# Will this change to a Trainium2 kernel pass its check?

The kernel runs 3 model parts in a row (tinyllama, hgrn, minicpm2) on the 8 cores of one Trainium2 chip. It is written with Tile and Bass and kept as a source tree under src/, which a build step joins into one file. The check builds it, runs it in the instruction-level simulator with the race detector on, and compares the outputs with a reference. The source before the change passes.

## The change

~~~diff
--- a/src/schedule.py
+++ b/src/schedule.py
@@ -33,36 +33,46 @@
 def prompt(cx, t, h, m):
     three = range(3)
     projects, attends, outputs, x1s, ins, outs, t.ends = ([f(cx, t, i) for i in three] for f in (t_project.project, t_attend.attend, t_output.output, t_output.finish, t_in.ffn_in, t_out.ffn_out, t_out.finish))
+    entries = [t_entry.entry(cx, t, i) for i in three]
+    cx.stream.advance()
+    t_weights.rotary(cx, t.p)
     t.vectors.clear()
-    cx.stream.advance()
     cx.consts.identity(t.gains.load, cx.consts.load_masks)
     cx.exchange.open()
     t.own.load()
     t_weights.own_columns(cx, t.p)
     t.gains.turn()
-    t_entry.entry(cx, t, 0)
+    run(entries[0])
     x, here = cx.stream.get("x0")
     warm(cx, 8, x[:, 0:512], here)
     cx.stream.free("x0", *t.x_read[0], cx.pe.now())
     cx.consts.shape_mask()
     t_weights.shape_rotary(cx, t.p)
-    step(projects[0])
-    t_entry.entry(cx, t, 1)
+    step(projects[0], projects[0])
+    keep_warm(cx, 7)
     run(projects[0])
-    step(attends[0], projects[1], attends[0])
-    t_entry.entry(cx, t, 2)
+    keep_warm(cx, 2)
+    step(attends[0])
+    step(entries[1])
+    step(attends[0])
+    keep_warm(cx, 2)
+    step(projects[1])
+    step(attends[0])
+    run(entries[1])
     cx.stream.free("x1", *t.x_read[1])
+    run(attends[0])
+    step(projects[1])
+    step(entries[2])
+    run(outputs[0], projects[1], entries[2])
     cx.stream.free("x2", *t.x_read[2])
-    run(projects[1], attends[0])
-    step(attends[1])
-    run(outputs[0])
-    step(projects[2], attends[1])
-    run(projects[2], attends[1])
+    step(projects[2], attends[1], projects[2], attends[1], attends[1])
+    run(projects[2])
     step(attends[2])
-    run(outputs[1])
+    run(attends[1], outputs[1])
     t.own.turn()
     step(attends[2], attends[2])
-    run(x1s[0], attends[2], outputs[2])
+    run(attends[2])
+    run(x1s[0], outputs[2])
     t_in.join_columns(cx, t)
     weave(ins[0], x1s[1], pause(5), x1s[2])
     t.vectors.load(t.vectors.cleared)
@@ -77,6 +87,9 @@
     run(outs[1])
     weave(outs[2], pause(1), t.ends[0])
     run(t.ends[1])
+def keep_warm(cx, count):
+    w, here = cx.stream.get("w_q")
+    warm(cx, count, w[:, 0:2, :].rearrange("p k n -> p (k n)"), here)
 def recurrence(cx, t, h):
     three = range(3)
     h.glu_done, h.trail_free = t.glu_done, [t.down[2]]
--- a/src/states.py
+++ b/src/states.py
@@ -30,8 +30,7 @@
     return t, h, m
 def order_of_loads(cx, t, h, ti, hi, mi):
     gate = lambda marks, i: Gate(lambda: marks.get(i))
-    x_qkv, wo_up, down = (lambda v: (v[:4], v[4:-3], v[-3:]))(t_weights.loads(cx, ti))
+    first, down = (lambda v: (v[:-3], v[-3:]))(t_weights.loads(cx, ti))
     hgrn, minicpm2 = h_weights.loads(hi), m_weights.loads(mi)
-    rotary = lambda: t_weights.rotary(cx, t.p)
-    return [*x_qkv, rotary, *wo_up, gate(t.x1all, 1), *down, *hgrn[:-1], gate(h.x1all, 0), hgrn[-1], *minicpm2]
+    return [*first, gate(t.x1all, 1), *down, *hgrn[:-1], gate(h.x1all, 0), hgrn[-1], *minicpm2]
 
--- a/src/tinyllama/attend.py
+++ b/src/tinyllama/attend.py
@@ -4,7 +4,11 @@
 PAIRS = ((0, 1), (2, 3))
 def attend(cx, s, i):
     nc, p, n = cx.nc, s.p, T * (i + 1)
-    ready = _softmax(cx, s, i, n)
+    weighed = _weigh(cx, s, i, n)
+    yield
+    ready = {}
+    for heads, rs, sm, end in weighed:
+        ready.update(zip(heads, normalize(cx, [p.p[:, h, 0:n] for h in heads], rs, sm, end)))
     yield
     turned = [_turned(cx, s, i, n, pair, [ready[h] for h in pair]) for pair in PAIRS]
     yield
@@ -19,11 +23,11 @@
     cx.arena.wide.give(out, end)
     s.attended[i] = m
     s.mixT[i] = end
-def _softmax(cx, s, i, n):
+def _weigh(cx, s, i, n):
     nc, p = cx.nc, s.p
     groups = ((0, 2), (1, 3)) if 2 * n <= 512 else ((0,), (1,), (2,), (3,))
     cols = p.soft_cols[:, 12 * i : 12 * i + 12]
-    ready, at = {}, 0
+    topped, weighed, at = [], [], 0
     for heads in groups:
         bank, free = cx.arena.wide.take()
         cx.hold(nc.tensor, *free, s.qkT[i], cx.consts.mask_ready)
@@ -35,12 +39,13 @@
             inst = nc.tensor.matmul(f[:, j, :], q, k, start=False, stop=True, skip_group_check=True)
         m = cx.pe.tick(inst)
         nm, sm, rs = (cols[:, 4 * c + at : 4 * c + at + len(heads)] for c in range(3))
-        top = tops(cx, f, nm, m)
+        topped.append((bank, heads, f, nm, sm, rs, tops(cx, f, nm, m)))
+        at += len(heads)
+    for bank, heads, f, nm, sm, rs, top in topped:
         end = exps(cx, [p.p[:, h, 0:n] for h in heads], f, nm, sm, top, *(s.p_read.get(h) for h in heads))
         cx.arena.wide.give(bank, end)
-        ready.update(zip(heads, normalize(cx, [p.p[:, h, 0:n] for h in heads], rs, sm, end)))
-        at += len(heads)
-    return ready
+        weighed.append((heads, rs, sm, end))
+    return weighed
 def _turned(cx, s, i, n, pair, ready):
     nc, p = cx.nc, s.p
     bank, free = cx.arena.small.take()
--- a/src/tinyllama/entry.py
+++ b/src/tinyllama/entry.py
@@ -15,6 +15,7 @@
         end = cx.dve.tick(nc.vector.tensor_tensor(p.hT[i][:, k0 : k0 + 8, :], bank.h.rearrange("p (k t) -> p k t", t=128), gain, ALU.mult))
         cx.arena.small.give(bank, end)
         s.hT[i].append(end)
+    yield
     ss, mean, r = (p.cols[:, 3 * i + j : 3 * i + j + 1] for j in range(3))
     squared = squares(cx, p.wide_junk[:], x[:], ss, here)
     s.r[i] = inverse_root(cx, r, mean, ss, D, squared)
--- a/src/tinyllama/project.py
+++ b/src/tinyllama/project.py
@@ -14,6 +14,8 @@
         lo += width
         if i == 2:
             cx.stream.free(n, m)
+        if n == "w_q":
+            yield
     s.projected[i] = m
     heads = bank.f[:, 0 : QUERY + E].rearrange("p (h e) -> p h e", e=E)
     read, end = rotate(cx, rot[:, 0:5, :], heads, p.cos[:, i, :], p.sin[:, i, :], r, p.first[:], p.second[:], m, s.r[i], p.ready, s.turned.get(i - 2))
--- a/src/tinyllama/weights.py
+++ b/src/tinyllama/weights.py
@@ -46,7 +46,7 @@
 def rotary(cx, p):
     ins, sem = cx.inputs("tinyllama"), cx.tc.alloc_semaphore("tinyllama_rotary")
     for j, n in enumerate(("cos", "sin")):
-        cx.nc.sync.dma_start(out=p.cs[:, :, j, :], in_=ins[n].rearrange("(i p) e -> p i e", p=128)).then_inc(sem, 16)
+        cx.nc.gpsimd.dma_start(out=p.cs[:, :, j, :], in_=ins[n].rearrange("(i p) e -> p i e", p=128)).then_inc(sem, 16)
     p.cs_in = Mark(sem, 32)
 def shape_rotary(cx, p):
     dve = cx.nc.vector
~~~

## Review

The diff rewrites the order of steps in prompt() of src/schedule.py, turns entry into a generator and adds keep_warm. The question here: in what order did the old prompt issue its steps?

~~~text
$ cat -n src/schedule.py | sed -n '1,80p'
1	from src.common.context import Context
2	from src.common.order import at_gap, pause, run, step, weave
3	from src.common.pipes import warm
4	from src.hgrn import ffn_in as h_in, ffn_out as h_out, gates as h_gates, output as h_output, weights as h_weights
5	from src.minicpm2 import cache as m_cache, entry as m_entry, ffn as m_ffn, output as m_output, project as m_project
6	from src.minicpm2 import scores as m_scores, values as m_values, warm as m_warm, weights as m_weights
7	from src.states import states
8	from src.tinyllama import attend as t_attend, entry as t_entry, ffn_in as t_in, ffn_out as t_out, output as t_output
9	from src.tinyllama import project as t_project, weights as t_weights
10	def build(tc, ins, outs):
11	    cx = Context(tc, ins, outs)
12	    with cx.stack:
13	        t, h, m = states(cx)
14	        with cx.critical("prompt"):
15	            prompt(cx, t, h, m)
16	        with cx.critical("recurrence"):
17	            recurrence(cx, t, h)
18	            recurrence_feed_forward(cx, h)
19	            arrived(cx, t.p.mixed, t.rows)
20	        store(cx, outs[0], t.p.mixed)
21	        tc.no_sync_barrier()
22	        with cx.critical("decode_attention"):
23	            decode_attention(cx, h, m)
24	        with cx.critical("decode_hidden"):
25	            decode_hidden(cx, h, m)
26	        store(cx, outs[1], h.p.parts)
27	        tc.no_sync_barrier()
28	        with cx.critical("decode_last"):
29	            m_ffn.ffn_out(cx, m)
30	            cx.exchange.finish()
31	            arrived(cx, [m.p.y2all], [m.y2all])
32	        cx.nc.sync.dma_start(out=outs[2][:, :], in_=flat(m.p.y2all))
33	def prompt(cx, t, h, m):
34	    three = range(3)
35	    projects, attends, outputs, x1s, ins, outs, t.ends = ([f(cx, t, i) for i in three] for f in (t_project.project, t_attend.attend, t_output.output, t_output.finish, t_in.ffn_in, t_out.ffn_out, t_out.finish))
36	    t.vectors.clear()
37	    cx.stream.advance()
38	    cx.consts.identity(t.gains.load, cx.consts.load_masks)
39	    cx.exchange.open()
40	    t.own.load()
41	    t_weights.own_columns(cx, t.p)
42	    t.gains.turn()
43	    t_entry.entry(cx, t, 0)
44	    x, here = cx.stream.get("x0")
45	    warm(cx, 8, x[:, 0:512], here)
46	    cx.stream.free("x0", *t.x_read[0], cx.pe.now())
47	    cx.consts.shape_mask()
48	    t_weights.shape_rotary(cx, t.p)
49	    step(projects[0])
50	    t_entry.entry(cx, t, 1)
51	    run(projects[0])
52	    step(attends[0], projects[1], attends[0])
53	    t_entry.entry(cx, t, 2)
54	    cx.stream.free("x1", *t.x_read[1])
55	    cx.stream.free("x2", *t.x_read[2])
56	    run(projects[1], attends[0])
57	    step(attends[1])
58	    run(outputs[0])
59	    step(projects[2], attends[1])
60	    run(projects[2], attends[1])
61	    step(attends[2])
62	    run(outputs[1])
63	    t.own.turn()
64	    step(attends[2], attends[2])
65	    run(x1s[0], attends[2], outputs[2])
66	    t_in.join_columns(cx, t)
67	    weave(ins[0], x1s[1], pause(5), x1s[2])
68	    t.vectors.load(t.vectors.cleared)
69	    h_weights.bias(cx, h.p)
70	    m_weights.rotary(cx, m.p)
71	    run(ins[1])
72	    t.vectors.turn()
73	    h_weights.forget_bias(cx, h)
74	    m_weights.shape_rotary(cx, m.p)
75	    run(ins[2])
76	    run(outs[0])
77	    run(outs[1])
78	    weave(outs[2], pause(1), t.ends[0])
79	    run(t.ends[1])
80	def recurrence(cx, t, h):
~~~

The lines gave the old order (49-65: each attend(i) ran with a known interleaving), but not what run, step and warm do. The diff delays normalize past a yield and holds all banks of a _weigh call at once. The question: which arena banks does _weigh take per i, and what does _turned wait on?

~~~text
$ cat -n src/tinyllama/attend.py | sed -n '1,80p'
1	from src.common.softmax import exps, normalize, tops
2	from src.common.types import ACT
3	from src.tinyllama.config import HEADS, T
4	PAIRS = ((0, 1), (2, 3))
5	def attend(cx, s, i):
6	    nc, p, n = cx.nc, s.p, T * (i + 1)
7	    ready = _softmax(cx, s, i, n)
8	    yield
9	    turned = [_turned(cx, s, i, n, pair, [ready[h] for h in pair]) for pair in PAIRS]
10	    yield
11	    out, free = cx.arena.wide.take()
12	    cx.hold(nc.tensor, *free, *s.v.values())
13	    for pair, mark in zip(PAIRS, turned):
14	        m = _mix(cx, s, i, pair, out, mark)
15	        if pair is PAIRS[0]:
16	            yield
17	    cx.hold(nc.vector, m)
18	    end = cx.dve.tick(nc.vector.tensor_copy(p.mixT[i][:], out.f[:, 0:256]))
19	    cx.arena.wide.give(out, end)
20	    s.attended[i] = m
21	    s.mixT[i] = end
22	def _softmax(cx, s, i, n):
23	    nc, p = cx.nc, s.p
24	    groups = ((0, 2), (1, 3)) if 2 * n <= 512 else ((0,), (1,), (2,), (3,))
25	    cols = p.soft_cols[:, 12 * i : 12 * i + 12]
26	    ready, at = {}, 0
27	    for heads in groups:
28	        bank, free = cx.arena.wide.take()
29	        cx.hold(nc.tensor, *free, s.qkT[i], cx.consts.mask_ready)
30	        f = bank.f[:, 0 : n * len(heads)].rearrange("p (h n) -> p h n", n=n)
31	        nc.tensor.matmul(f[:, :, n - T : n], cx.consts.eye[:], cx.consts.mask[:].unsqueeze(1).to_broadcast([128, len(heads), T]), start=True, stop=False, skip_group_check=True)
32	        for j, h in enumerate(heads):
33	            lo = 64 * (h % 2)
34	            q, k = p.qkT[lo : lo + 64, h // 2, n - T : n], p.qkT[lo : lo + 64, 2, 0:n]
35	            inst = nc.tensor.matmul(f[:, j, :], q, k, start=False, stop=True, skip_group_check=True)
36	        m = cx.pe.tick(inst)
37	        nm, sm, rs = (cols[:, 4 * c + at : 4 * c + at + len(heads)] for c in range(3))
38	        top = tops(cx, f, nm, m)
39	        end = exps(cx, [p.p[:, h, 0:n] for h in heads], f, nm, sm, top, *(s.p_read.get(h) for h in heads))
40	        cx.arena.wide.give(bank, end)
41	        ready.update(zip(heads, normalize(cx, [p.p[:, h, 0:n] for h in heads], rs, sm, end)))
42	        at += len(heads)
43	    return ready
44	def _turned(cx, s, i, n, pair, ready):
45	    nc, p = cx.nc, s.p
46	    bank, free = cx.arena.small.take()
47	    cx.hold(nc.tensor, *free, *ready)
48	    for j, h in enumerate(pair):
49	        for b in range(i + 1):
50	            at = n * j + T * b
51	            inst = nc.tensor.transpose(bank.h[:, at : at + T], p.p[:, h, T * b : T * b + T], cx.consts.eye[:])
52	    m = cx.pe.tick(inst)
53	    s.p_read.update({h: m for h in pair})
54	    cx.hold(nc.scalar, m, *(s.pT_read.get(h) for h in pair))
55	    out = p.pT[:, pair[0] : pair[1] + 1, 0:n]
56	    end = cx.act.tick(nc.scalar.activation(out, bank.h[:, 0 : 2 * n].rearrange("p (h n) -> p h n", n=n), ACT.Copy))
57	    cx.arena.small.give(bank, end)
58	    return end
59	def _mix(cx, s, i, pair, out, turned):
60	    nc, p = cx.nc, s.p
61	    cx.hold(nc.tensor, turned)
62	    for b in range(i + 1):
63	        for h in pair:
64	            lo, c = 64 * (h % 2), T * (h // 2)
65	            inst = nc.tensor.matmul(out.f[lo : lo + 64, c : c + T], p.v[:, b, :], p.pT[:, h, T * b : T * b + T], start=b == 0, stop=b == i)
66	    m = cx.pe.tick(inst)
67	    s.pT_read.update({h: m for h in pair})
68	    return m
~~~

Lines 24-40: i=0 and 1 take two wide banks, i=2 takes four, and the old code gave each back before the next take; p.p is guarded by p_read, set in _turned at line 53, so order matters. From the diff's new yield after w_q: what does project hold, take and record, and where does each step end?

~~~text
$ cat -n src/tinyllama/project.py | sed -n '1,60p'
1	from src.common.pipes import chain, turn
2	from src.common.rope import rotate
3	from src.common.types import ACT
4	from src.tinyllama.config import E, KEYS, QKV, QUERY, SCORE_SCALE, T
5	def project(cx, s, i):
6	    nc, p = cx.nc, s.p
7	    hT, r, rot = p.hT[i], p.cols[:, 3 * i + 2 : 3 * i + 3], p.rot[i % 2]
8	    bank, free = cx.arena.wide.take()
9	    lo, waits = 0, {0: [*free, s.hT[i][0]], 8: [s.hT[i][1]]}
10	    for n, width in (("w_q", QUERY), ("w_k", KEYS), ("w_v", KEYS)):
11	        w, here = cx.stream.get(n)
12	        waits[0].append(here)
13	        m = cx.pe.tick(chain(cx, bank.f[:, lo : lo + width], [(hT[:, k, :], w[:, k, :]) for k in range(16)], waits))
14	        lo += width
15	        if i == 2:
16	            cx.stream.free(n, m)
17	    s.projected[i] = m
18	    heads = bank.f[:, 0 : QUERY + E].rearrange("p (h e) -> p h e", e=E)
19	    read, end = rotate(cx, rot[:, 0:5, :], heads, p.cos[:, i, :], p.sin[:, i, :], r, p.first[:], p.second[:], m, s.r[i], p.ready, s.turned.get(i - 2))
20	    cx.hold(nc.vector, end)
21	    end = cx.dve.tick(nc.vector.tensor_copy(rot[:, 5, :], rot[:, 4, :]))
22	    cx.hold(nc.scalar, read)
23	    s.v[i] = cx.act.tick(nc.scalar.activation(p.v[:, i, :], bank.f[:, QUERY + E : QKV], ACT.Copy, scale=r))
24	    cx.arena.wide.give(bank, s.v[i])
25	    yield
26	    flat = rot[:].rearrange("p h e -> p (h e)")
27	    bank, m = turn(cx, [(lambda h, b=b: h[:, T * b : T * b + T], flat[:, 128 * b : 128 * b + 128]) for b in range(3)], end)
28	    s.turned[i] = m
29	    t = slice(T * i, T * i + T)
30	    blocks = bank.h[:, 0:384].rearrange("p (b t) -> p b t", t=T)
31	    cx.hold(nc.scalar, m)
32	    cx.act.tick(nc.scalar.activation(p.qkT[:, 0:2, t], blocks[:, 0:2, :], ACT.Copy, scale=SCORE_SCALE))
33	    s.qkT[i] = cx.act.tick(nc.scalar.activation(p.qkT[:, 2, t], blocks[:, 2, :], ACT.Copy))
34	    cx.arena.small.give(bank, s.qkT[i])
~~~

From the takes at attend.py lines 28 and 46 and the give at line 40: where under src/common do the arena, its take and give, the stream and tick lie?

~~~text
$ grep -rnE '^ *(def|class) |yield' src/common
src/common/norm.py:2:def squares(cx, junk, x, out, *after):
src/common/norm.py:6:def inverse_root(cx, out, mean, ss, width, *after):
src/common/norm.py:12:def gathered_root(cx, cols, every, slots, width, n, *after):
src/common/norm.py:19:def row(cx, out, scale, *after):
src/common/reduce.py:2:def groups_of(own, rest=0):
src/common/reduce.py:7:def send_partial(cx, name, stage, every, groups, lhs, weights, *after):
src/common/reduce.py:25:        yield
src/common/reduce.py:27:def add_parts(cx, every, rows, arrived):
src/common/arena.py:12:class Placed:
src/common/arena.py:13:    def __init__(self, arena, tensor):
src/common/arena.py:15:    def __getitem__(self, key):
src/common/arena.py:18:class Bank(Placed):
src/common/arena.py:21:class Ring:
src/common/arena.py:22:    def __init__(self, banks):
src/common/arena.py:24:    def take(self):
src/common/arena.py:26:    def give(self, bank, *marks):
src/common/arena.py:28:class Arena:
src/common/arena.py:29:    def __init__(self, nc, stack):
src/common/arena.py:40:    def tile(self, area, name, shape, dtype=BF16, at=None):
src/common/arena.py:47:    def reuse(self, area, at=0):
src/common/arena.py:49:def _product(xs):
src/common/stream.py:2:class Load:
src/common/stream.py:3:    def __init__(self, name, shape, pieces, calm=False):
src/common/stream.py:6:    def bytes(self):
src/common/stream.py:11:class Pad:
src/common/stream.py:12:    def __init__(self, size):
src/common/stream.py:14:class Gate:
src/common/stream.py:15:    def __init__(self, mark):
src/common/stream.py:17:class Stream:
src/common/stream.py:19:    def __init__(self, cx, loads):
src/common/stream.py:40:    def advance(self):
src/common/stream.py:61:    def _send(self, x, pieces, sem):
src/common/stream.py:71:    def _may_go(self, x):
src/common/stream.py:73:    def get(self, name):
src/common/stream.py:78:    def free(self, name, *marks):
src/common/order.py:3:class Progress:
src/common/order.py:4:    def __init__(self, cx, name):
src/common/order.py:6:    def tick(self, inst):
src/common/order.py:10:    def now(self):
src/common/order.py:12:class Holds:
(96 lines in all)
~~~

The project lines show steps ending after w_q, after rotate and after turn, with one wide bank held across the new yield. The listing places Ring and reuse in src/common/arena.py. The question: how many banks do wide and small hold, and what happens on a take from an empty ring?

~~~text
$ cat -n src/common/arena.py | sed -n '1,53p'
1	from src.common.types import BF16, F32, U8
2	AREAS = {
3	    "const": 7040,
4	    "ring": 121600,
5	    "early": 20128,
6	    "flow": 10368,
7	    "mix": 12288,
8	    "entry": 12416,
9	    "parts": 12288,
10	    "work": 16512,
11	}
12	class Placed:
13	    def __init__(self, arena, tensor):
14	        self.arena, self.tensor, self.name, self.shape = arena, tensor, tensor.name, tensor.shape
15	    def __getitem__(self, key):
16	        self.arena.touched[self.name] = self
17	        return self.tensor[key]
18	class Bank(Placed):
19	    f = property(lambda self: self[:])
20	    h = property(lambda self: self[:].bitcast(BF16))
21	class Ring:
22	    def __init__(self, banks):
23	        self.left = [(b, ()) for b in banks]
24	    def take(self):
25	        return self.left.pop(0)
26	    def give(self, bank, *marks):
27	        self.left.append((bank, marks))
28	class Arena:
29	    def __init__(self, nc, stack):
30	        self.nc, self.touched = nc, {}
31	        pad = -nc.sbuf_base % 32
32	        base = nc.sbuf_base + pad
33	        self.slab = stack.enter_context(nc.sbuf_tensor("arena", [128, pad + sum(AREAS.values())], U8))
34	        self.start, self.end, self.used = {}, {}, {}
35	        for name, size in AREAS.items():
36	            self.start[name], self.end[name], self.used[name] = base, base + size, base
37	            base += size
38	        self.banks = [Bank(self, stack.enter_context(nc.psum_tensor(f"bank{i}", [128, 512], F32))) for i in range(8)]
39	        self.small, self.wide = Ring(self.banks[0:2]), Ring(self.banks[2:8])
40	    def tile(self, area, name, shape, dtype=BF16, at=None):
41	        size = (4 if dtype == F32 else 2) * _product(shape[1:])
42	        offset = self.used[area] if at is None else self.start[area] + at
43	        assert offset + size <= self.end[area], f"{name}: {size} bytes at {offset - self.start[area]} of area {area}"
44	        if at is None:
45	            self.used[area] = -(-(offset + size) // 32) * 32
46	        return Placed(self, self.nc.alloc_sbuf_tensor_at(name, list(shape), dtype, offset=offset))
47	    def reuse(self, area, at=0):
48	        self.used[area] = self.start[area] + at
49	def _product(xs):
50	    n = 1
51	    for x in xs:
52	        n *= x
53	    return n
~~~

The earlier listing places Load, Gate and Stream in src/common/stream.py, and the diff moves rotary, the advance and the frees of x1 and x2. The question: on which queue are loads sent, when may a load reuse bytes, and what do get and free wait for?

~~~text
$ cat -n src/common/stream.py | sed -n '1,80p'
1	from src.common.order import Mark
2	class Load:
3	    def __init__(self, name, shape, pieces, calm=False):
4	        self.name, self.shape, self.pieces, self.calm = name, shape, pieces, calm
5	        self.after, self.freed, self.mark, self.tile = [], None, None, None
6	    def bytes(self):
7	        n = 2
8	        for x in self.shape[1:]:
9	            n *= x
10	        return -(-n // 32) * 32
11	class Pad:
12	    def __init__(self, size):
13	        self.size = size
14	class Gate:
15	    def __init__(self, mark):
16	        self.mark = mark
17	class Stream:
18	    SEMS = 14
19	    def __init__(self, cx, loads):
20	        self.cx, self.queue = cx, [x for x in loads if not isinstance(x, Pad)]
21	        self.loads = {x.name: x for x in loads if isinstance(x, Load)}
22	        self.sems = [cx.tc.alloc_semaphore(f"stream{k}") for k in range(self.SEMS)]
23	        self.calm_sems = [cx.tc.alloc_semaphore(f"calm{k}") for k in range(2)]
24	        self.counts, self.sent = {}, 0
25	        size = cx.arena.end["ring"] - cx.arena.start["ring"]
26	        head, live = 0, []
27	        for x in loads:
28	            if isinstance(x, Pad):
29	                head += x.size
30	            if not isinstance(x, Load):
31	                continue
32	            if head + x.bytes() > size:
33	                head = 0
34	            lo, hi = head, head + x.bytes()
35	            x.after = [y for a, b, y in live if a < hi and lo < b]
36	            left = [(a, min(b, lo), y) for a, b, y in live if a < lo] + [(max(a, hi), b, y) for a, b, y in live if b > hi]
37	            live = left + [(lo, hi, x)]
38	            x.tile = cx.arena.tile("ring", x.name, x.shape, at=lo)
39	            head = hi
40	    def advance(self):
41	        cx, nc = self.cx, self.cx.nc
42	        while self.queue and self._may_go(self.queue[0]):
43	            x = self.queue.pop(0)
44	            if isinstance(x, Gate):
45	                cx.hold(nc.sync, x.mark())
46	                continue
47	            if callable(x):
48	                x()
49	                continue
50	            if not x.pieces:
51	                x.mark = [m for y in x.after for m in y.freed]
52	                continue
53	            for y in x.after:
54	                cx.hold(nc.sync, *y.freed)
55	            if x.calm:
56	                for n, piece in enumerate(x.pieces):
57	                    x.mark = [x.mark[-1] if n else None, self._send(x, [piece], self.calm_sems[n % 2])]
58	            else:
59	                self.sent += 1
60	                x.mark = self._send(x, x.pieces, self.sems[self.sent % self.SEMS])
61	    def _send(self, x, pieces, sem):
62	        sp, count = self.cx.nc.sync, self.counts.get(sem.name, 0)
63	        if count:
64	            self.cx.hold(sp, Mark(sem, count))
65	        for part, source in pieces:
66	            source = source(sp) if callable(source) else source
67	            sp.dma_start(out=part(x.tile), in_=source).then_inc(sem, 16)
68	            count += 16
69	        self.counts[sem.name] = count
70	        return Mark(sem, count)
71	    def _may_go(self, x):
72	        return x.mark() is not None if isinstance(x, Gate) else callable(x) or all(y.freed is not None for y in x.after)
73	    def get(self, name):
74	        self.advance()
75	        x = self.loads[name]
76	        assert x.mark is not None, f"{name} has not been sent for"
77	        return x.tile, x.mark
78	    def free(self, name, *marks):
79	        self.loads[name].freed = marks
80	        self.advance()
~~~

From the diff's hunk in entry.py, which adds a yield before the squares: which marks does entry record before and after that yield, and is x_read complete when prompt() frees x0, x1 and x2?

~~~text
$ cat -n src/tinyllama/entry.py | sed -n '1,40p'
1	from src.common.norm import inverse_root, squares
2	from src.common.pipes import turn
3	from src.common.types import ALU
4	from src.tinyllama.config import D, STEP
5	def entry(cx, s, i):
6	    nc, p = cx.nc, s.p
7	    x, here = cx.stream.get(f"x{i}")
8	    s.hT[i] = []
9	    for half in range(2):
10	        k0 = 8 * half
11	        cols = [512 * (k // STEP) + k % STEP for k in range(k0, k0 + 8)]
12	        bank, m = turn(cx, [(lambda h, k=k: h[:, 128 * k : 128 * k + 128], x[:, c : c + 512 - STEP + 1 : STEP]) for k, c in enumerate(cols)], here)
13	        gain = s.gains.cols[:, k0 : k0 + 8].unsqueeze(2).to_broadcast([128, 8, 128])
14	        cx.hold(nc.vector, m, s.gains.ready)
15	        end = cx.dve.tick(nc.vector.tensor_tensor(p.hT[i][:, k0 : k0 + 8, :], bank.h.rearrange("p (k t) -> p k t", t=128), gain, ALU.mult))
16	        cx.arena.small.give(bank, end)
17	        s.hT[i].append(end)
18	    ss, mean, r = (p.cols[:, 3 * i + j : 3 * i + j + 1] for j in range(3))
19	    squared = squares(cx, p.wide_junk[:], x[:], ss, here)
20	    s.r[i] = inverse_root(cx, r, mean, ss, D, squared)
21	    s.x_read[i] = m, squared
~~~

Six wide banks form a FIFO (arena.py line 39). From p.wide_junk, written later now by the moved squares, and p.cs, loaded earlier now: where are these tiles placed, and where are they read and written?

~~~text
$ grep -rnE 'wide_junk|\bcs\b|cs_in|keep_warm|def warm|soft_cols|\.first\b|\.second\b|x_read|p_read' src
src/states.py:22:        (t, "x_read r hT projected turned v qkT p_read pT_read attended mixT x1 x1_turned hid parts down y0 rows"),
src/minicpm2/warm.py:3:def warm_up(cx, s, count):
src/minicpm2/project.py:19:    read, end = rotate(cx, [p.rot[:, :, c, :] for c in range(2)], heads, p.cos[:], p.sin[:], scale, p.first[:], p.second[:], m, r, p.ready, s.hidden_free)
src/minicpm2/plan.py:7:    p.cs = tile("const", "cs3", [N, 2, 32])
src/minicpm2/plan.py:23:    p.first, p.second = (tile("work", n, [N, GROUPS + 1, 64], F32) for n in ("first3", "second3"))
src/minicpm2/weights.py:27:        nc.gpsimd.dma_start(out=p.cs[:, j, :], in_=ins[n].rearrange("o e -> (o e)").partition_broadcast(N)).then_inc(sem, 16)
src/minicpm2/weights.py:28:    p.cs_in = Mark(sem, 32)
src/minicpm2/weights.py:31:    cx.hold(dve, p.cs_in)
src/minicpm2/weights.py:33:        cx.dve.tick(dve.tensor_copy(p.cos[:, 32 * h : 32 * h + 32], p.cs[:, 0, :]))
src/minicpm2/weights.py:34:        p.ready = cx.dve.tick(dve.tensor_scalar(p.sin[:, 32 * h : 32 * h + 32], p.cs[:, 1, :], (-1.0, 1.0)[h], None, ALU.mult))
src/schedule.py:46:    cx.stream.free("x0", *t.x_read[0], cx.pe.now())
src/schedule.py:54:    cx.stream.free("x1", *t.x_read[1])
src/schedule.py:55:    cx.stream.free("x2", *t.x_read[2])
src/common/pipes.py:2:def warm(cx, count, rhs, *after):
src/tinyllama/project.py:19:    read, end = rotate(cx, rot[:, 0:5, :], heads, p.cos[:, i, :], p.sin[:, i, :], r, p.first[:], p.second[:], m, s.r[i], p.ready, s.turned.get(i - 2))
src/tinyllama/plan.py:6:    p.cs = tile("const", "cs", [128, 3, 2, 32])
src/tinyllama/plan.py:9:    p.soft_cols = tile("const", "soft_cols", [128, 36], F32)
src/tinyllama/plan.py:14:    p.first, p.second = (tile("early", n, [128, 5, 64], F32) for n in ("first", "second"))
src/tinyllama/plan.py:31:    p.wide_junk = tile("entry", "wide_junk", [128, 2048], at=0)
src/tinyllama/weights.py:49:        cx.nc.sync.dma_start(out=p.cs[:, :, j, :], in_=ins[n].rearrange("(i p) e -> p i e", p=128)).then_inc(sem, 16)
src/tinyllama/weights.py:50:    p.cs_in = Mark(sem, 32)
src/tinyllama/weights.py:53:    cx.hold(dve, p.cs_in)
src/tinyllama/weights.py:55:        cx.dve.tick(dve.tensor_copy(p.cos[:, :, 32 * h : 32 * h + 32], p.cs[:, :, 0, :]))
src/tinyllama/weights.py:56:        p.ready = cx.dve.tick(dve.tensor_scalar(p.sin[:, :, 32 * h : 32 * h + 32], p.cs[:, :, 1, :], (-1.0, 1.0)[h], None, ALU.mult))
src/tinyllama/attend.py:25:    cols = p.soft_cols[:, 12 * i : 12 * i + 12]
src/tinyllama/attend.py:39:        end = exps(cx, [p.p[:, h, 0:n] for h in heads], f, nm, sm, top, *(s.p_read.get(h) for h in heads))
src/tinyllama/attend.py:53:    s.p_read.update({h: m for h in pair})
src/tinyllama/entry.py:19:    squared = squares(cx, p.wide_junk[:], x[:], ss, here)
src/tinyllama/entry.py:21:    s.x_read[i] = m, squared
~~~

From p, the plan object that attend, project and entry share, the tinyllama folder likely has its placements in src/tinyllama/plan.py. The question: which tiles share which bytes in each area, with what offsets?

~~~text
$ cat -n src/tinyllama/plan.py | sed -n '1,75p'
1	from types import SimpleNamespace
2	from src.common.types import F32
3	def plan(cx):
4	    tile, three = cx.arena.tile, range(3)
5	    p = SimpleNamespace()
6	    p.cs = tile("const", "cs", [128, 3, 2, 32])
7	    p.cos, p.sin = tile("const", "cosf", [128, 3, 64], F32), tile("const", "sinf", [128, 3, 64], F32)
8	    p.cols = tile("const", "cols", [128, 16], F32)
9	    p.soft_cols = tile("const", "soft_cols", [128, 36], F32)
10	    p.junk = tile("early", "junk", [128, 256], F32)
11	    p.hT = [tile("early", f"hT{i}", [128, 16, 128]) for i in three]
12	    p.qkT = tile("early", "qkT", [128, 3, 384])
13	    p.v = tile("early", "v", [128, 3, 64])
14	    p.first, p.second = (tile("early", n, [128, 5, 64], F32) for n in ("first", "second"))
15	    p.rot = [tile("early", f"rot{i}", [128, 6, 64]) for i in range(2)]
16	    cx.arena.reuse("early", 1024)
17	    p.glu = [tile("early", f"glu{i}", [128, 512], F32) for i in three]
18	    p.row = [tile("early", f"row{i}", [128, 128], F32) for i in three]
19	    cx.arena.reuse("early", 13312)
20	    p.hid = [tile("early", f"hid{i}", [128, 768]) for i in three]
21	    p.y0m = [tile("early", f"y0m{i}", [128, 258]) for i in three]
22	    p.mixT = [tile("flow", f"mixT{i}", [128, 256]) for i in three]
23	    p.x1 = tile("flow", "x1", [128, 3, 256], F32)
24	    p.x1m = [tile("flow", f"x1m{i}", [128, 258]) for i in three]
25	    p.y0 = [tile("flow", f"y0_{i}", [128, 256]) for i in three]
26	    p.xb = [tile("flow", f"xb{i}", [128, 256]) for i in range(2)]
27	    p.xown = tile("flow", "xown", [128, 3, 256])
28	    p.mixed = [tile("mix", f"mixed{i}", [128, 8, 256]) for i in three]
29	    p.x1all = [tile("entry", f"x1all{i}", [128, 8, 258]) for i in three]
30	    p.parts = [tile("parts", f"parts{i}", [128, 8, 256]) for i in three]
31	    p.wide_junk = tile("entry", "wide_junk", [128, 2048], at=0)
32	    p.stage = [tile("work", f"stage{i}", [128, 8, 256]) for i in range(2)]
33	    p.stage.append(tile("work", "stage2", [128, 8, 256], at=8192))
34	    p.p = tile("work", "p", [128, 4, 384])
35	    p.pT = tile("work", "pT", [128, 4, 384])
36	    return p
~~~

plan.py line 31 puts wide_junk at bytes 0 to 4096 of area entry, where line 29 puts x1all0 (8*258*2 = 4128 bytes); stage2 overlaps p and pT. From outputs and x1s in the diff: who writes x1all0, from which core, and what in output and finish precedes it?

~~~text
$ cat -n src/tinyllama/output.py | sed -n '1,50p'
1	from src.common.norm import squares
2	from src.common.pipes import turn_out
3	from src.common.reduce import add_parts, groups_of, send_partial
4	from src.common.types import ALU, F32
5	from src.tinyllama.config import NEXT, REST, T
6	def output(cx, s, i):
7	    p = s.p
8	    w, here = cx.stream.get("wo")
9	    lhs = [p.mixT[i][:, 128 * k : 128 * k + 128] for k in range(2)]
10	    s.mixed[i] = yield from send_partial(cx, f"mix{i}", p.stage[i % 2], p.mixed[i], groups_of(NEXT, REST), lhs, [w[:, k, :] for k in range(2)], here, s.mixT[i], *cx.exchange.ends(f"mix{i - 2}"))
11	    if i == 2:
12	        cx.stream.free("wo", cx.pe.now())
13	def finish(cx, s, i):
14	    nc, p = cx.nc, s.p
15	    bank, m = add_parts(cx, p.mixed[i], slice(0, T), s.mixed[i])
16	    cx.hold(nc.vector, m, p.xown_in, s.x1_turned.get(i - 2))
17	    xb = p.xb[i % 2]
18	    b = cx.dve.tick(nc.vector.tensor_tensor(xb[:], bank.f[:, 0:256], p.xown[:, i, :], ALU.add))
19	    s.x1[i] = cx.dve.tick(nc.vector.tensor_tensor(p.x1[:, i, :], bank.f[:, 0:256], p.xown[:, i, :], ALU.add))
20	    cx.arena.wide.give(bank, s.x1[i])
21	    yield
22	    end = turn_out(cx, xb, 256, p.x1m[i], s.own.cols[:], b, s.own.ready)
23	    s.x1_turned[i] = cx.pe.now()
24	    stat = squares(cx, p.junk[:], p.x1[:, i, :], p.x1m[i][:].bitcast(F32)[:, 128:129], s.x1[i])
25	    s.x1all[i] = cx.exchange.gather(f"x1{i}", p.x1all[i][:], p.x1m[i][:], end, stat)
~~~

The plan showed wide_junk and x1all0 on the same bytes. The question: on which engine does send_partial act, and what does it hold?

~~~text
$ grep -rnE '^' src/common/reduce.py
1:from src.common.types import ACT
2:def groups_of(own, rest=0):
3:    out = [(slice(2 * own * j, 2 * own * (j + 1)), lambda t, j=j: t[:, 2 * j : 2 * j + 2, 0:own], own) for j in range(4)]
4:    if rest:
5:        out.append((slice(8 * own, 8 * (own + rest)), lambda t: t[:, :, own : own + rest], rest))
6:    return out
7:def send_partial(cx, name, stage, every, groups, lhs, weights, *after):
8:    nc, pe, ends = cx.nc, cx.nc.tensor, []
9:    for j, (cols, part, shape) in enumerate(groups):
10:        bank, free = cx.arena.wide.take()
11:        cx.hold(pe, *free, *after)
12:        width = cols.stop - cols.start
13:        for k, (lhsT, w) in enumerate(zip(lhs, weights)):
14:            inst = pe.matmul(bank.f[:, 0:width], lhsT, w[:, cols], start=k == 0, stop=k == len(lhs) - 1)
15:        m = cx.pe.tick(inst)
16:        src = bank.f[:, 0:width].rearrange("p (c n) -> p c n", n=shape)
17:        if j % 2:
18:            cx.hold(nc.vector, m, *after)
19:            end = cx.dve.tick(nc.vector.tensor_copy(part(stage), src))
20:        else:
21:            cx.hold(nc.scalar, m, *after)
22:            end = cx.act.tick(nc.scalar.activation(part(stage), src, ACT.Copy))
23:        cx.arena.wide.give(bank, end)
24:        ends.append(end)
25:        yield
26:    return cx.exchange.scatter(name, every[:], stage[:].rearrange("p c n -> p (c n)"), *ends)
27:def add_parts(cx, every, rows, arrived):
28:    pe, n = cx.nc.tensor, every.shape[2]
29:    bank, free = cx.arena.wide.take()
30:    cx.hold(pe, *free, arrived, cx.consts.ready)
31:    for c in range(8):
32:        inst = pe.matmul(bank.f[0 : rows.stop - rows.start, 0:n], cx.consts.eye[:, rows], every[:, c, :], start=c == 0, stop=c == 7)
33:    return bank, cx.pe.tick(inst)
~~~

Line 25 of output.py gathers into x1all0 after the stage copies of lines 19 and 22 in reduce.py; stages use i % 2, so stage2 stays out; squares' engine was not shown. From cx.exchange, likely in src/common/exchange.py: does a peer write x1all0 directly, and what orders that write against this core's squares?

~~~text
$ cat -n src/common/exchange.py | sed -n '1,80p'
1	from functools import reduce
2	from operator import and_
3	from concourse.replica_groups import get_cc_xor_peer_info
4	from src.common.order import Mark
5	from src.common.types import F32, I32
6	NODE = 128
7	class Exchange:
8	    ARRIVALS = 16
9	    def __init__(self, cx):
10	        self.cx, self.sent = cx, []
11	    def gather(self, name, every, mine, *after):
12	        return self._send(name, every, mine, after, repeat="R p f -> S p R f")
13	    def scatter(self, name, every, mine, *after):
14	        return self._send(name, every, mine, after, rearrange="R p (S f) -> S p R f")
15	    def _send(self, name, every, mine, after, **pattern):
16	        cx, pool = self.cx, self.cx.nc.gpsimd
17	        arrived, done = (cx.tc.alloc_semaphore(f"{name}_{end}") for end in ("in", "out"))
18	        cx.hold(pool, *after)
19	        pool.remote_dma_broadcast_einops(every.bitcast(I32), mine.bitcast(I32), remote_sem=arrived, local_sem=done, **pattern)
20	        end = Mark(done, pool.remote_dma_broadcast_local_sem_inc)
21	        self.sent.append((name, end))
22	        return Mark(arrived, self.ARRIVALS)
23	    def to_first(self, name, tiles, *after):
24	        cx, pool = self.cx, self.cx.nc.gpsimd
25	        arrived, done = (cx.tc.alloc_semaphore(f"{name}_{end}") for end in ("in", "out"))
26	        cx.hold(pool, *after)
27	        for arm in pool.switch_core_id(n=NODE):
28	            routes = [get_cc_xor_peer_info(arm.logical - arm.logical % 8 + r, r) for r in range(8)]
29	            mask = reduce(and_, (x.peer_dma_mask for x in routes))
30	            each, mine = len(tiles) * mask.bit_count(), routes[arm.logical % 8]
31	            for every, own in tiles:
32	                lo, n = arm.logical % 8 * own.shape[1], own.shape[1]
33	                pool.remote_dma(every[:, lo : lo + n], own, remote_sem=arrived, local_sem=done, pid=mine.peer_pid, routing_id=mine.peer_routing_id, dma_engine_mask=mask)
34	            if arm.logical % 8:
35	                pool.sem_inc(arrived, 8 * each)
36	        self.sent.append((name, Mark(done, each)))
37	        return Mark(arrived, 8 * each)
38	    def open(self):
39	        cx, t = self.cx, self.cx.consts.minus_half
40	        every = cx.arena.tile("const", "hello", [128, 8, 1], F32)
41	        self.opened = self.gather("hello", every[:], t[:], cx.consts.half_ready)
42	    def ends(self, *kinds):
43	        return [end for name, end in self.sent if name.startswith(kinds)]
44	    def finish(self):
45	        self.cx.hold(self.cx.nc.gpsimd, self.opened, *self.ends(""))
~~~

The exchange lines answer yes: line 19 broadcasts straight into every core's tile after the sender's own marks alone, and no receiver permission appears in _send. Does the check report the unordered overlap of wide_junk and x1all0? The bodies of run, squares, exps and warm, and the load order, were not read.

## Verdict

1. The change splits entry before squares and moves the squares of entry(2) behind outputs[0].
2. plan.py:29,31: x1all0 occupies bytes 0-4128 of area entry, and wide_junk bytes 0-4096. entry.py:19 passes wide_junk to squares.
3. Peers write x1all0 directly: output.py:25 gathers and exchange.py:18-19 holds only sender marks. A peer's x1_0 needs this core's mix0 through add_parts (output.py:15, reduce.py:30). mix0 needs the stage copies (reduce.py:17-26).
4. Before, entry(2) was issued ahead of outputs[0] (schedule.py:53,58), so engine order likely placed its squares before a stage copy, and mix0 carried that order to peers. Now run(outputs[0], projects[1], entries[2]), likely sequential, issues the squares after mix0's copies. No read line orders them before a peer's x1_0 write; mix1 is not waited for by finish(0). This weighs most and likely fires.
5. Banks: _weigh at i=2 takes four of six wide banks (arena.py:39); at most one other is held by project, none by then. Closed.
6. p.p: the third step of attends[i] sets p_read (attend.py:53) before the next _weigh. Stages use i%2 (output.py:10), bytes 0-8192 of work; p begins at 8192. Closed.
7. cs has its own const bytes (plan.py:6), and cs_in is still set before shape_rotary. The gpsimd queue, x-load order, keep_warm's bank and scratch inside exps were not read; open, weighed lower.

Forecast: data race.

## The check

~~~text
tile_stack_tinyllama_hgrn_minicpm2.py: 46 modules, 1594 lines
E   concourse.bass_interp.WorkerRaceCondition: Worker process crashed during simulation: 1 (exit code 1), 2 (exit code 1), 3 (exit code 1), 4 (exit code 1), 5 (exit code 1), 6 (exit code 1), 7 (exit code 1), 8 (exit code 1)
E   Worker 1 raised bass_rust.RaceCondition: Multi-core race on timed_kernel/x1all0_175: prior op issued by core 0, current op issued by core 4 (detected on core 0)
E   WRITE(timed_kernel/x1all0_175) without proper synchronization with prior op WRITE(timed_kernel/wide_junk_181) which is core 0 Activation instruction #24, but this WRITE is only synchronized with core 0 Activation instructions through #21.
E   Prior Instruction I-658 : ACT Activation wait:S[stream6]>=16 out=[dt.bfloat16@timed_kernel/wide_junk_181_set:[[2048, 128], [1, 2048]], dt.float32@timed_kernel/cols_135_set+6:[[16, 128], [1, 1]]] in=[dt.bfloat16@timed_kernel/x2_113_set:[[2048, 128], [1, 2048]], 0, 1, 0] func=ActivationFunctionType.Square  update:S[act]++1 layer=timed_kernel
E   Current Instruction I-926 :  PL RemoteDMABroadcastHostgenTriggerAnt wait:S[act]>=42 out=[dt.int32@timed_kernel/x1all0_175_set:[[1032, 128], [1, 1032]]] in=[dt.int32@timed_kernel/x1m0_163_set:[[129, 128], [1, 129]]] contiguous_bytes=516 remote_sem=134 remote_sem_name=x10_in local_sem_update=SyncUpdate(sync_type='semaphore', id=135, ant_name='x10_out', update_mode='sem-add-imm', update_value=16, update_reg=None) src_stride_d=0 src_stride_i=262144 src_stride_j=0 dst_stride_s=516 dst_stride_i=262144 dst_stride_j=0 dim_i=128 dim_j=1 dst_shared=False cce=0 cce_dtype=0 replica_group_size=8 port_peer_only=False  layer=timed_kernel
E   Prior WRITE AP: PhysicalAccessPattern(ap=[[2048, 128], [1, 2048]], offset=0, dtype=dt.bfloat16, dynamic_ap_info=None, memref='timed_kernel/wide_junk_181', memsetref='timed_kernel/wide_junk_181_set', shape_register=None, bass_ap=None)
E   Current WRITE AP: PhysicalAccessPattern(ap=[[1032, 128], [1, 129]], offset=516, dtype=dt.int32, dynamic_ap_info=None, memref='timed_kernel/x1all0_175', memsetref='timed_kernel/x1all0_175_set', shape_register=None, bass_ap=None)
E   Shadow view of prior WRITE:67
E   Shadow view of current WRITE:552
E   Prior Instruction Traceback:
E     File "test_sim_stack_tinyllama_hgrn_minicpm2.py", line 1161, in test_tile_stack_tinyllama_hgrn_minicpm2
E       _rtest()
E     File "test_sim_stack_tinyllama_hgrn_minicpm2.py", line 867, in test_tile_stack_tinyllama_hgrn_minicpm2
E       _ret = tile_stack_tinyllama_hgrn_minicpm2_kernel(tc, ins, outs)
E     File "src/main.py:6, in tile_stack_tinyllama_hgrn_minicpm2_kernel
E       schedule__build(tc, ins, outs)
E     File "src/schedule.py:15, in schedule__build
E       schedule__prompt(cx, t, h, m)
E     File "src/schedule.py:66, in schedule__prompt
E       common_order__run(outputs[0], projects[1], entries[2])
E     File "src/common/order.py:28, in common_order__run
E       for _ in s:
E     File "src/tinyllama/entry.py:20, in tinyllama_entry__entry
E       squared = common_norm__squares(cx, p.wide_junk[:], x[:], ss, here)
E     File "src/common/norm.py:4, in common_norm__squares
E       cx.squared = cx.act.tick(cx.nc.scalar.activation(junk, x, common_types__ACT.Square, accum_out=out))
E   Current Instruction Traceback:
E     File "test_sim_stack_tinyllama_hgrn_minicpm2.py", line 1161, in test_tile_stack_tinyllama_hgrn_minicpm2
E       _rtest()
E     File "test_sim_stack_tinyllama_hgrn_minicpm2.py", line 867, in test_tile_stack_tinyllama_hgrn_minicpm2
E       _ret = tile_stack_tinyllama_hgrn_minicpm2_kernel(tc, ins, outs)
E     File "src/main.py:6, in tile_stack_tinyllama_hgrn_minicpm2_kernel
E       schedule__build(tc, ins, outs)
E     File "src/schedule.py:15, in schedule__build
E       schedule__prompt(cx, t, h, m)
E     File "src/schedule.py:75, in schedule__prompt
E       common_order__run(x1s[0], outputs[2])
E     File "src/common/order.py:28, in common_order__run
E       for _ in s:
E     File "src/tinyllama/output.py:25, in tinyllama_output__finish
...
E       pool.remote_dma_broadcast_einops(every.bitcast(common_types__I32), mine.bitcast(common_types__I32), remote_sem=arrived, local_sem=done, **pattern)
E     File "concourse/bass.py", line 830, in remote_dma_broadcast_einops
E   (The other workers' errors are in this exception's `raised`, and on stderr.)
1 failed
~~~

## Finding the cause

The output confirms the overlap: core 0's squares of x2 (Activation #24) is unordered with core 4's x1_0 broadcast, which reached only #21. It also shows norm.py line 4 sets cx.squared. The question: do squares and inverse_root depend on anything that would forbid issuing entries[2] before outputs[0]?

~~~text
$ cat -n src/common/norm.py | sed -n '1,25p'
1	from src.common.types import ACT, ALU, AX, EPS, F32
2	def squares(cx, junk, x, out, *after):
3	    cx.hold(cx.nc.scalar, cx.squared, *after)
4	    cx.squared = cx.act.tick(cx.nc.scalar.activation(junk, x, ACT.Square, accum_out=out))
5	    return cx.squared
6	def inverse_root(cx, out, mean, ss, width, *after):
7	    nc, n = cx.nc, out.shape[0]
8	    cx.hold(nc.vector, *after)
9	    m = cx.dve.tick(nc.vector.tensor_scalar(mean, ss, 1.0 / width, EPS, ALU.mult, ALU.add))
10	    cx.hold_pool(m, cx.consts.ready)
11	    return cx.pool.tick(nc.gpsimd.tensor_tensor(out, mean, cx.consts.minus_half[0:n], ALU.pow))
12	def gathered_root(cx, cols, every, slots, width, n, *after):
13	    nc = cx.nc
14	    pitch = every.shape[2] // 2
15	    parts = every[0:n].rearrange("p c f -> p (c f)").bitcast(F32).rearrange("p (c f) -> p f c", f=pitch)[:, pitch - 1, 0:slots]
16	    cx.hold(nc.vector, *after)
17	    m = cx.dve.tick(nc.vector.tensor_reduce(cols[:, 0:1], parts, AX.X, ALU.add))
18	    return inverse_root(cx, cols[:, 2:3], cols[:, 1:2], cols[:, 0:1], width, m)
19	def row(cx, out, scale, *after):
20	    nc = cx.nc
21	    bank, free = cx.arena.small.take()
22	    cx.hold(nc.tensor, *free, cx.consts.ready, *after)
23	    m = cx.pe.tick(nc.tensor.matmul(bank.f[:, 0:128], scale.to_broadcast([128, 128]), cx.consts.eye32[:], start=True, stop=True))
24	    cx.hold(nc.scalar, m)
25	    end = cx.act.tick(nc.scalar.activation(out, bank.f[:, 0:128], ACT.Copy))
~~~

The output names order.py line 28 as the loop inside run, whose body was not read. The question: does run exhaust its sequences one after another, and does a mark on an engine cover the earlier instructions of that engine?

~~~text
$ cat -n src/common/order.py | sed -n '1,60p'
1	from collections import namedtuple
2	Mark = namedtuple("Mark", "sem value section", defaults=(None,))
3	class Progress:
4	    def __init__(self, cx, name):
5	        self.cx, self.sem, self.count = cx, cx.tc.alloc_semaphore(name), 0
6	    def tick(self, inst):
7	        inst.then_inc(self.sem, 1)
8	        self.count += 1
9	        return self.now()
10	    def now(self):
11	        return Mark(self.sem, self.count, self.cx.section) if self.count else None
12	class Holds:
13	    def __init__(self, cx):
14	        self.cx, self.passed = cx, {}
15	    def __call__(self, engine, *marks):
16	        for m in marks:
17	            if isinstance(m, list):
18	                self(engine, *m)
19	                continue
20	            if m is None or m.section not in (None, self.cx.section):
21	                continue
22	            key = engine.engine, m.sem.name, m.section
23	            if self.passed.get(key, 0) < m.value:
24	                engine.wait_ge(m.sem, m.value)
25	                self.passed[key] = m.value
26	def run(*stages):
27	    for s in stages:
28	        for _ in s:
29	            pass
30	def step(*stages):
31	    for s in stages:
32	        next(s, None)
33	def pause(gaps):
34	    for _ in range(gaps):
35	        yield
36	def at_gap(stage, *args):
37	    stage(*args)
38	    yield
39	def weave(main, *others):
40	    left = list(others)
41	    for _ in main:
42	        while left:
43	            if next(left[0], left) is left:
44	                left.pop(0)
45	                continue
46	            break
47	    run(*left)
~~~

The traceback places run(outputs[0], projects[1], entries[2]) at schedule.py line 66. The question: what is the exact text of the changed prompt around that line, and which steps precede it?

~~~text
$ cat -n src/schedule.py | sed -n '44,80p'
44	    t.gains.turn()
45	    run(entries[0])
46	    x, here = cx.stream.get("x0")
47	    warm(cx, 8, x[:, 0:512], here)
48	    cx.stream.free("x0", *t.x_read[0], cx.pe.now())
49	    cx.consts.shape_mask()
50	    t_weights.shape_rotary(cx, t.p)
51	    step(projects[0], projects[0])
52	    keep_warm(cx, 7)
53	    run(projects[0])
54	    keep_warm(cx, 2)
55	    step(attends[0])
56	    step(entries[1])
57	    step(attends[0])
58	    keep_warm(cx, 2)
59	    step(projects[1])
60	    step(attends[0])
61	    run(entries[1])
62	    cx.stream.free("x1", *t.x_read[1])
63	    run(attends[0])
64	    step(projects[1])
65	    step(entries[2])
66	    run(outputs[0], projects[1], entries[2])
67	    cx.stream.free("x2", *t.x_read[2])
68	    step(projects[2], attends[1], projects[2], attends[1], attends[1])
69	    run(projects[2])
70	    step(attends[2])
71	    run(attends[1], outputs[1])
72	    t.own.turn()
73	    step(attends[2], attends[2])
74	    run(attends[2])
75	    run(x1s[0], outputs[2])
76	    t_in.join_columns(cx, t)
77	    weave(ins[0], x1s[1], pause(5), x1s[2])
78	    t.vectors.load(t.vectors.cleared)
79	    h_weights.bias(cx, h.p)
80	    m_weights.rotary(cx, m.p)
~~~

norm.py lines 3-4 show squares on the scalar engine, holding cx.squared and the load's mark; order.py lines 26-29 show run exhausting its stages in turn; schedule.py line 66 is the guilty line. Does issuing entries[2] first there restore the order and let the check pass?

The message names a broadcast into x1all0 by core 4, synchronized with core 0's Activation only through #21, over core 0's wide_junk write #24. Both tiles start at byte 0 of area entry (plan.py:29,31). The write is the Square of entry(2) (norm.py:4). A peer sends x1_0 once mix0 has arrived from this core (output.py:15, reduce.py:30), and mix0 waits for the stage copies, the scalar ones included (reduce.py:22-26). The squares were formerly issued before outputs[0], so those copies' act marks covered them. The change makes run(outputs[0], projects[1], entries[2]) in schedule.py:66 exhaust outputs[0] first, so the squares come after the last act mark that mix0 carries. Nothing else held back the peers. Issuing entries[2] first restores the order and keeps the split entry.

~~~diff
--- a/src/schedule.py
+++ b/src/schedule.py
@@ -63,7 +63,7 @@
     run(attends[0])
     step(projects[1])
     step(entries[2])
-    run(outputs[0], projects[1], entries[2])
+    run(entries[2], outputs[0], projects[1])
     cx.stream.free("x2", *t.x_read[2])
     step(projects[2], attends[1], projects[2], attends[1], attends[1])
     run(projects[2])
~~~

The check likely passes: the squares of entry(2) precede the scalar stage copies, whose act marks the mix0 scatter holds, so every peer's x1_0 write comes after them. The remaining risk lies in parts not read, such as the gpsimd load of cs and the inside of exps.

~~~text
tile_stack_tinyllama_hgrn_minicpm2.py: 46 modules, 1594 lines
Relative error of output 0 in the simulator: 4.346e-03
Relative error of output 1 in the simulator: 6.054e-03
Relative error of output 2 in the simulator: 5.971e-03
1 passed
~~~

## Why

In src/tinyllama/plan.py, wide_junk and x1all0 both start at byte 0 of area entry. The changed src/schedule.py ran outputs[0] to its end before the second step of entries[2], so the Square of x2 into wide_junk followed the stage copies whose marks the mix0 scatter holds. A peer's x1_0 broadcast, which follows the arrival of mix0, was then unordered with that Square: RaceCondition on x1all0, core 4 against core 0, Activation #24 against coverage through #21. Running entries[2] before outputs[0], the one line changed, passed.

In these runs, the kernel raced when the Square of entry(2) into wide_junk was issued after the mix0 stage copies, and held, in the source before the change and in the repaired version, when it was issued before them.

Read before the verdict: src/schedule.py:1-80, src/tinyllama/attend.py:1-80, src/tinyllama/project.py:1-60, src/common/arena.py:1-53, src/common/stream.py:1-80, src/tinyllama/entry.py:1-40, src/tinyllama/plan.py:1-75, src/tinyllama/output.py:1-50, src/common/exchange.py:1-80.
